# Will this change to a Trainium2 kernel pass its check?

The kernel runs 3 model parts in a row (persimmon, moonl, qwen317) on the 8 cores of one Trainium2 chip. It is written with Tile and Bass and kept as a source tree under src/, which a build step joins into one file. The check builds it, runs it in the instruction-level simulator with the race detector on, and compares the outputs with a reference. The source before the change passes.

## The change

~~~diff
--- a/src/common/tables.py
+++ b/src/common/tables.py
@@ -6,18 +6,20 @@
 OUT_OF_SIGHT = -1e30
 SEL = 80
 SWAP = 2 * P + 2 * SEL + 16
-def build(job):
-    nc, m = job.nc, job.mem
+def load(job):
     table = np.zeros((P, 3 * P + 2 * SEL + 16), np.float32)
     table[:, :P] = np.eye(P)
     table[:, P : 2 * P] = np.where(np.arange(P)[:, None] >= np.arange(P)[None, :], 0.0, OUT_OF_SIGHT)
     table[np.arange(P), 2 * P + SEL + np.arange(P) % 16] = 1.0
     table[np.arange(P), SWAP + (np.arange(P) ^ 32)] = 1.0
-    source = nc.inline_tensor(table, name="tables")
+    source = job.nc.inline_tensor(table, name="tables")
+    batch = Batch(job, job.act, "tables_landed")
+    batch.load(job.mem.table32[:], source[:, :])
+    job.table_landed = batch.landed()
+def cast(job):
+    m = job.mem
     job.touch(m.table32, m.table16)
-    batch = Batch(job, job.act, "tables_landed")
-    batch.load(m.table32[:], source[:, :])
-    hold(job.dve, batch.landed())
+    hold(job.dve, job.table_landed)
     job.tables_ready = job.V.tick(job.dve.tensor_copy(m.table16[:], m.table32[:]))
     job.ident = m.table16[:, :P]
     job.causal = m.table16[:, P : 2 * P]
--- a/src/persimmon/attention.py
+++ b/src/persimmon/attention.py
@@ -2,7 +2,7 @@
 from src.persimmon.config import HEAD, HEADS
 class View:
     prefix, heads, chunks, chunks_a_step = "p_", HEADS, 4, 1
-    fillers = {0: 3, 1: 2, 2: 2, 3: 2, 4: 2, 5: 1, 6: 1}
+    fillers = {0: 2, 1: 1, 4: 10, 5: 1, 6: 1}
     def __init__(self, job):
         self.job, self.mem = job, job.mem
         self.operands = [job.mem.qkT], [job.mem.v], [job.mem.wo]
--- a/src/persimmon/norm_in.py
+++ b/src/persimmon/norm_in.py
@@ -28,7 +28,7 @@
     hold(job.act, job.norm_cols_ready)
     block = lambda k: src[:].rearrange("p (c k) -> p k c", k=BLOCKS)[:, k, :]
     gain, bias = (lambda k: m.norm_cols[:, 0, k : k + 1]), (lambda k: m.norm_cols[:, 1, k : k + 1])
-    marks, _ = flip_rows(job, block, ROWS, BLOCKS, banks, out, gain, bias, (normed,))
+    marks, _ = flip_rows(job, block, ROWS, BLOCKS, banks, out, gain, bias, (normed, job.tables_ready))
     job.result([out], marks)
 def arrange(job, half):
     m, marks = job.mem, []
--- a/src/persimmon/opening.py
+++ b/src/persimmon/opening.py
@@ -15,9 +15,9 @@
                 plan.load_own_rows(job, half, j, batch)
         self.own = [[b.landed()] for b in batches]
         plan.load_inputs(job)
-        tables.build(job)
-        self.rows = Batch(job, job.act, "rows_landed")
-        plan.load_rows(job, self.rows)
+        tables.load(job)
+        self.rows, self.angles = Batch(job, job.act, "rows_landed"), Batch(job, job.act, "angles_landed")
+        plan.load_rows(job, self.rows, self.angles)
         job.act.preload_act_table_set("natural_log_exp_and_others")
         norms.constants(job)
         job.v_marks, job.qkT_marks = [None] * 6, [None] * 6
@@ -26,12 +26,13 @@
         job, m = self.job, self.mem
         normed = norm_in.norm_half(job, half, self.own[half])
         if not half:
+            tables.cast(job)
             norm_in.columns(job)
         job.pe_ready = job.tables_ready
         norm_in.flip_half(job, half, normed, m.banks[4:6] if half else m.banks[6:8])
     def spread(self, vectors):
         tables.vectors(self.job, vectors)
-        spread_rows(self.job, self.rows.landed(), self.mem.banks[2:4])
+        spread_rows(self.job, self.rows.landed(), self.angles.landed(), self.mem.banks[2:4])
         turn_tables(self.job)
     def arrange(self, half):
         marks = norm_in.arrange(self.job, half)
@@ -49,9 +50,11 @@
         self.rotation.finish(self.sets[t])
     def flip(self, t, bank):
         self.rotation.flip(t, self.sets[t], self.mem.banks[bank])
-    def projections(self, tiles):
+    def projections(self, tiles, vectors):
         for t in tiles:
             self.all(t)
+            if t == 0:
+                self.spread(vectors)
             if t == 1:
                 self.arrange(1)
             self.begin(t)
--- a/src/persimmon/plan.py
+++ b/src/persimmon/plan.py
@@ -74,7 +74,7 @@
             w = ins[f"persimmon_w_{n}"].rearrange("(p k) c -> p k c", k=16)
             ks = slice(8 * part, 8 * part + 8)
             job.wqkv_marks[part].append(load(m.wqkv[:, j, ks, :], w[:, ks, :]))
-def load_rows(job, batch):
+def load_rows(job, batch, angles):
     m, ins, at = job.mem, job.ins, 0
     job.touch(m.small_rows, m.angles)
     for n in ("b_q", "b_k", "b_v", "g_qn", "g_kn"):
@@ -82,7 +82,7 @@
         batch.load(m.small_rows[:, at : at + src.shape[1]], src)
         at += src.shape[1]
     for j, n in enumerate(("cos", "sin")):
-        batch.load(m.angles[:, j], ins[f"persimmon_{n}"].rearrange("(t p) c -> p t c", p=128))
+        angles.load(m.angles[:, j], ins[f"persimmon_{n}"].rearrange("(t p) c -> p t c", p=128))
 def load_weights(job, after):
     m, ins, load = job.mem, job.ins, job.stream.load
     job.touch(m.wo, m.wup, m.wdn)
--- a/src/persimmon/rotate.py
+++ b/src/persimmon/rotate.py
@@ -5,7 +5,7 @@
 Op, Act = mybir.AluOpType, mybir.ActivationFunctionType
 AX = mybir.AxisListType
 PARTS = ((slice(0, TURN), slice(TURN, 2 * TURN), -1.0), (slice(TURN, 2 * TURN), slice(0, TURN), 1.0))
-def spread_rows(job, landed, banks):
+def spread_rows(job, landed, angles_landed, banks):
     m, pe = job.mem, job.pe
     job.touch(m.ones, m.small_rows, m.qkv_bias, m.head_gain, *(b.pair for b in banks))
     job.ones_ready = job.V.tick(job.dve.memset(m.ones[:], 1.0))
@@ -18,11 +18,12 @@
     job.act.activation(m.qkv_bias[:, 512:], banks[1].f32[:, :256], Act.Copy)
     gains = m.head_gain[:].rearrange("p j e -> p (j e)")
     banks[1].free = job.A.tick(job.act.activation(gains, banks[1].f32[:, 256:384], Act.Copy))
-    job.spread_marks = [banks[0].free, banks[1].free, landed]
+    job.spread_marks = [banks[0].free, banks[1].free]
+    job.angles_landed = angles_landed
 def tables(job):
     m, pool, G = job.mem, job.pool, job.G
     job.touch(m.turn_a, m.turn_b, m.angles, m.head_gain)
-    hold(pool, *job.spread_marks)
+    hold(pool, *job.spread_marks, job.angles_landed)
     cos, sin = m.angles[:, 0], m.angles[:, 1]
     for j, scale in ((0, SCALE), (1, 1.0)):
         every = lambda cut: m.head_gain[:, j, cut].unsqueeze(1).broadcast_to([128, TILES, cut.stop - cut.start])
--- a/src/schedule.py
+++ b/src/schedule.py
@@ -34,9 +34,8 @@
             opening.norm(1)
         x.gather(m.first1[:], m.flipped1[:])
     with job.section():
-        opening.spread(p_plan.VECTORS + m_plan.VECTORS + q_plan.VECTORS)
         opening.arrange(0)
-        opening.projections(range(5))
+        opening.projections(range(5), p_plan.VECTORS + m_plan.VECTORS + q_plan.VECTORS)
         steps = p_attention.begin(job).tiles(range(6), sender(job))
         advance(steps, 2)
         opening.all(5)
~~~

## Review

This look at src/schedule.py asks in which order the sections call the opening, spread, arrange, projections and the attention steps around line 34.

~~~text
$ cat -n src/schedule.py | sed -n '1,80p'
1	from src.common.attend import advance, finish
2	from src.moonl import attention as m_attention
3	from src.moonl import config as m_config
4	from src.moonl import enter as m_enter
5	from src.moonl import middle as m_middle
6	from src.moonl import mlp as m_mlp
7	from src.moonl import plan as m_plan
8	from src.moonl import project as m_project
9	from src.moonl import tail as m_tail
10	from src.persimmon import attention as p_attention
11	from src.persimmon import middle as p_middle
12	from src.persimmon import mlp as p_mlp
13	from src.persimmon import opening as p_opening
14	from src.persimmon import plan as p_plan
15	from src.persimmon import tail as p_tail
16	from src.qwen317 import attend as q_attend
17	from src.qwen317 import enter as q_enter
18	from src.qwen317 import finish as q_finish
19	from src.qwen317 import plan as q_plan
20	from src.qwen317 import prepare as q_prepare
21	from src.qwen317 import project as q_project
22	def numbered(m, name, numbers):
23	    return [getattr(m, f"{name}{i}") for i in numbers]
24	def sender(job):
25	    return lambda tile: getattr(job.mem, f"send{tile % 3}")
26	def persimmon_opening(job):
27	    m, x = job.mem, job.exchange
28	    with x.block([m.first0[:], m.first1[:]], sends=2):
29	        with job.section():
30	            opening = p_opening.Opening(job)
31	            opening.norm(0)
32	        x.gather(m.first0[:], m.flipped0[:])
33	        with job.section():
34	            opening.norm(1)
35	        x.gather(m.first1[:], m.flipped1[:])
36	    with job.section():
37	        opening.spread(p_plan.VECTORS + m_plan.VECTORS + q_plan.VECTORS)
38	        opening.arrange(0)
39	        opening.projections(range(5))
40	        steps = p_attention.begin(job).tiles(range(6), sender(job))
41	        advance(steps, 2)
42	        opening.all(5)
43	        m_plan.load_projections(job, [opening.full[5]])
44	        opening.begin(5)
45	        advance(steps, 1)
46	        opening.finish(4)
47	        opening.flip(3, 7)
48	        advance(steps, 2)
49	        opening.flip(4, 7)
50	        advance(steps, 1)
51	        opening.finish(5)
52	        advance(steps, 2)
53	        opening.flip(5, 7)
54	        opening.close(7)
55	    return opening.own, steps
56	def persimmon_attention_up(job, own, steps):
57	    m, x = job.mem, job.exchange
58	    received = numbered(m, "recv", range(6))
59	    if True:
60	        for t in range(6):
61	            if t == 4:
62	                with job.section():
63	                    advance(steps, 1)
64	                    normed = p_middle.norm_rows(job, 0, own[0], m.ring(0, 1, 7))
65	                    p_middle.flip_half(job, 0, normed, (m.banks[0], m.banks[1]))
66	                x.gather(m.gathered0[:], m.flipped0[:])
67	            with job.section():
68	                _, rows, copies = finish(steps)
69	                job.result([rows], copies)
70	            x.scatter(received[t][:], rows[:])
71	        assert next(steps, None) is None
72	        up = p_mlp.Up(job)
73	        with job.section():
74	            up.blocks(0, range(0, 1))
75	            normed = p_middle.norm_rows(job, 1, own[1], m.ring(6, 7))
76	            up.blocks(0, range(1, 4))
77	            p_middle.flip_half(job, 1, normed, (m.banks[4], m.banks[5]))
78	        x.gather(m.gathered1[:], m.flipped1[:])
79	        with job.section():
80	            up.blocks(0, range(4, 8))
~~~

The schedule shows spread at line 37 ahead of arrange(0) at 38 and projections at 39, inside one section; arrange, begin and attention follow. This look at src/persimmon/opening.py asks what projections, all, begin and arrange do, and in what order.

~~~text
$ cat -n src/persimmon/opening.py | sed -n '1,80p'
1	from src.common import norms, tables
2	from src.common.stream import Batch
3	from src.persimmon import norm_in, plan
4	from src.persimmon.qkv import project
5	from src.persimmon.rotate import Rotation, spread_rows
6	from src.persimmon.rotate import tables as turn_tables
7	class Opening:
8	    def __init__(self, job):
9	        m = self.mem = job.mem
10	        self.job = job
11	        job.touch(m.rows0, m.rows1)
12	        batches = [Batch(job, engine, f"own_rows{half}") for half, engine in enumerate((job.sp, job.act))]
13	        for j in range(3):
14	            for half, batch in enumerate(batches):
15	                plan.load_own_rows(job, half, j, batch)
16	        self.own = [[b.landed()] for b in batches]
17	        plan.load_inputs(job)
18	        tables.build(job)
19	        self.rows = Batch(job, job.act, "rows_landed")
20	        plan.load_rows(job, self.rows)
21	        job.act.preload_act_table_set("natural_log_exp_and_others")
22	        norms.constants(job)
23	        job.v_marks, job.qkT_marks = [None] * 6, [None] * 6
24	        self.rotation, self.sets, self.full, self.flipped = Rotation(job), {}, {}, {}
25	    def norm(self, half):
26	        job, m = self.job, self.mem
27	        normed = norm_in.norm_half(job, half, self.own[half])
28	        if not half:
29	            norm_in.columns(job)
30	        job.pe_ready = job.tables_ready
31	        norm_in.flip_half(job, half, normed, m.banks[4:6] if half else m.banks[6:8])
32	    def spread(self, vectors):
33	        tables.vectors(self.job, vectors)
34	        spread_rows(self.job, self.rows.landed(), self.mem.banks[2:4])
35	        turn_tables(self.job)
36	    def arrange(self, half):
37	        marks = norm_in.arrange(self.job, half)
38	        if half:
39	            plan.load_weights(self.job, marks[-2:])
40	            plan.load_bias_rows(self.job)
41	        self.flipped.update(dict.fromkeys(range(3 * half, 3 * half + 3), marks))
42	    def banks(self, t):
43	        return (self.mem.banks[7], self.mem.banks[6]) if t == 5 else (self.mem.banks[t % 3], self.mem.banks[3 + t % 3])
44	    def all(self, t):
45	        self.full[t] = project(self.job, t, self.flipped[t], *self.banks(t))
46	    def begin(self, t):
47	        self.sets[t] = self.rotation.begin(t, self.full[t], *self.banks(t))
48	    def finish(self, t):
49	        self.rotation.finish(self.sets[t])
50	    def flip(self, t, bank):
51	        self.rotation.flip(t, self.sets[t], self.mem.banks[bank])
52	    def projections(self, tiles):
53	        for t in tiles:
54	            self.all(t)
55	            if t == 1:
56	                self.arrange(1)
57	            self.begin(t)
58	            if t:
59	                self.finish(t - 1)
60	            if t > 1:
61	                self.flip(t - 2, 6 + t % 2)
62	    def close(self, bank):
63	        tables.columns(self.job, self.mem.banks[bank])
64	        self.job.result([self.mem.hT], [self.sets[5].flipped])
~~~

The schedule also left open what spread writes. This look at src/persimmon/rotate.py asks which banks, tiles and waits spread_rows and tables use, and which readers depend on spread_marks.

~~~text
$ cat -n src/persimmon/rotate.py | sed -n '1,80p'
1	from concourse import mybir
2	from src.common.norms import inverse_root
3	from src.common.order import Ring, hold
4	from src.persimmon.config import EPS, HEAD, SCALE, TILES, TURN
5	Op, Act = mybir.AluOpType, mybir.ActivationFunctionType
6	AX = mybir.AxisListType
7	PARTS = ((slice(0, TURN), slice(TURN, 2 * TURN), -1.0), (slice(TURN, 2 * TURN), slice(0, TURN), 1.0))
8	def spread_rows(job, landed, banks):
9	    m, pe = job.mem, job.pe
10	    job.touch(m.ones, m.small_rows, m.qkv_bias, m.head_gain, *(b.pair for b in banks))
11	    job.ones_ready = job.V.tick(job.dve.memset(m.ones[:], 1.0))
12	    hold(pe, job.ones_ready, landed)
13	    pe.matmul(banks[0].f32, m.ones[:1, :], m.small_rows[:, :512], start=True, stop=True)
14	    full = job.P.tick(pe.matmul(banks[1].f32[:, :384], m.ones[:1, :], m.small_rows[:, 512:], start=True, stop=True))
15	    hold(job.dve, full)
16	    banks[0].free = job.V.tick(job.dve.tensor_copy(m.qkv_bias[:, :512], banks[0].f32))
17	    hold(job.act, full)
18	    job.act.activation(m.qkv_bias[:, 512:], banks[1].f32[:, :256], Act.Copy)
19	    gains = m.head_gain[:].rearrange("p j e -> p (j e)")
20	    banks[1].free = job.A.tick(job.act.activation(gains, banks[1].f32[:, 256:384], Act.Copy))
21	    job.spread_marks = [banks[0].free, banks[1].free, landed]
22	def tables(job):
23	    m, pool, G = job.mem, job.pool, job.G
24	    job.touch(m.turn_a, m.turn_b, m.angles, m.head_gain)
25	    hold(pool, *job.spread_marks)
26	    cos, sin = m.angles[:, 0], m.angles[:, 1]
27	    for j, scale in ((0, SCALE), (1, 1.0)):
28	        every = lambda cut: m.head_gain[:, j, cut].unsqueeze(1).broadcast_to([128, TILES, cut.stop - cut.start])
29	        rest = slice(2 * TURN, HEAD)
30	        for to, other, sign in PARTS:
31	            pool.tensor_tensor(m.turn_a[:, :, j, to], cos, every(to), Op.mult)
32	            last = G.tick(pool.tensor_tensor(m.turn_b[:, :, j, to], sin, every(other), Op.mult))
33	            hold(pool, last)
34	            last = G.tick(pool.tensor_scalar(m.turn_b[:, :, j, to], m.turn_b[:, :, j, to], sign * scale, None, Op.mult))
35	        last = G.tick(pool.tensor_copy(m.turn_a[:, :, j, rest], every(rest)))
36	        if scale != 1.0:
37	            hold(pool, last)
38	            last = G.tick(pool.tensor_scalar(m.turn_a[:, :, j, :], m.turn_a[:, :, j, :], scale, None, Op.mult))
39	    job.turn_ready = last
40	class Scratch:
41	    def __init__(self, m, i):
42	        self.qk, self.turned, self.squares = (getattr(m, f"{n}{i}") for n in ("qk", "turned", "squares"))
43	        self.crossed, self.qkr, self.sums = (getattr(m, f"{n}{i}") for n in ("crossed", "qkr", "qk_sums"))
44	        self.squared = self.reduced = self.summed = self.flipped = self.ready = None
45	class Rotation:
46	    def __init__(self, job):
47	        self.job, self.sets = job, Ring([Scratch(job.mem, i) for i in range(2)])
48	    def begin(self, t, full, qk_bank, v_bank):
49	        job, m, s = self.job, self.job.mem, self.sets.next()
50	        dve, act, pool = job.dve, job.act, job.pool
51	        job.touch(m.qkv_bias, m.v, m.turn_a, m.turn_b, qk_bank.pair, v_bank.pair)
52	        job.touch(s.qk, s.turned, s.squares, s.crossed)
53	        hold(dve, full, s.squared, s.summed, *job.spread_marks)
54	        flat = s.qk[:].rearrange("p h e -> p (h e)")
55	        qk = qk_bank.free = job.V.tick(dve.tensor_tensor(flat, qk_bank.f32, m.qkv_bias[:, :512], Op.add))
56	        hold(act, qk, s.reduced)
57	        s.squared = job.A.tick(act.activation(s.squares[:], s.qk[:], Act.Square))
58	        v_bank.free = job.V.tick(dve.tensor_tensor(m.v[:, t, :], v_bank.f32[:, :256], m.qkv_bias[:, 512:], Op.add))
59	        job.v_marks[t] = v_bank.free
60	        four = lambda ap: ap.rearrange("p (j h) e -> p j h e", j=2)
61	        spread = lambda ap: ap.unsqueeze(2).broadcast_to([128, 2, 4, ap.shape[-1]])
62	        hold(pool, qk, job.turn_ready, s.ready)
63	        turned = job.G.tick(pool.tensor_tensor(four(s.turned[:]), four(s.qk[:]), spread(m.turn_a[:, t]), Op.mult))
64	        for to, other, _ in PARTS:
65	            crossed = four(s.crossed[:, :, to])
66	            last = job.G.tick(pool.tensor_tensor(crossed, four(s.qk[:, :, other]), spread(m.turn_b[:, t, :, to]), Op.mult))
67	        hold(pool, turned, last)
68	        both = s.turned[:, :, : 2 * TURN]
69	        s.summed = job.G.tick(pool.tensor_tensor(both, both, s.crossed[:], Op.add))
70	        return s
71	    def finish(self, s):
72	        job, dve = self.job, self.job.dve
73	        sums, scale = s.sums[:, :8], s.sums[:, 8:]
74	        job.touch(s.sums, s.qkr, s.squares, s.turned)
75	        hold(dve, s.squared)
76	        s.reduced = job.V.tick(dve.tensor_reduce(sums, s.squares[:], AX.X, Op.add))
77	        ready = inverse_root(job, scale, sums, 1.0 / HEAD, EPS, s.reduced)
78	        hold(dve, ready, s.summed, s.flipped)
79	        out = s.qkr[:].rearrange("p (h e) -> p h e", h=8)
80	        spread = scale.unsqueeze(2).broadcast_to([128, 8, HEAD])
~~~

The schedule did not show how the tables are loaded. This look at src/common/tables.py asks what build holds, what vectors does, and which tiles its casts and transposes use.

~~~text
$ cat -n src/common/tables.py | sed -n '1,60p'
1	import numpy as np
2	from src.common.arena import BF16, F32
3	from src.common.order import hold
4	from src.common.stream import Batch
5	P = 128
6	OUT_OF_SIGHT = -1e30
7	SEL = 80
8	SWAP = 2 * P + 2 * SEL + 16
9	def build(job):
10	    nc, m = job.nc, job.mem
11	    table = np.zeros((P, 3 * P + 2 * SEL + 16), np.float32)
12	    table[:, :P] = np.eye(P)
13	    table[:, P : 2 * P] = np.where(np.arange(P)[:, None] >= np.arange(P)[None, :], 0.0, OUT_OF_SIGHT)
14	    table[np.arange(P), 2 * P + SEL + np.arange(P) % 16] = 1.0
15	    table[np.arange(P), SWAP + (np.arange(P) ^ 32)] = 1.0
16	    source = nc.inline_tensor(table, name="tables")
17	    job.touch(m.table32, m.table16)
18	    batch = Batch(job, job.act, "tables_landed")
19	    batch.load(m.table32[:], source[:, :])
20	    hold(job.dve, batch.landed())
21	    job.tables_ready = job.V.tick(job.dve.tensor_copy(m.table16[:], m.table32[:]))
22	    job.ident = m.table16[:, :P]
23	    job.causal = m.table16[:, P : 2 * P]
24	def adder(job, tile, rows):
25	    start = 2 * P + SEL - 16 * tile
26	    return job.mem.table16[:, start : start + rows]
27	def swap(job):
28	    return job.mem.table16[:, SWAP : SWAP + P]
29	def vectors(job, names):
30	    m, at, first = job.mem, 0, {}
31	    job.touch(m.vec_rows)
32	    batch = Batch(job, job.act, "vectors_landed")
33	    for name in names:
34	        src = job.ins[name]
35	        n = src.shape[0] // P
36	        batch.load(m.vec_rows[at : at + n, :], src.rearrange("(n p) -> n p", p=P))
37	        first[name], at = at, at + n
38	    job.vec_first, job.vec_count, job.vec_landed = first, at, batch.landed()
39	def columns(job, bank):
40	    m, n = job.mem, job.vec_count
41	    job.touch(m.vec_rows, m.vec_cols, bank.pair)
42	    hold(job.pe, job.tables_ready, job.vec_landed, bank.free)
43	    flipped = job.P.tick(job.pe.transpose(bank.b16[:, :n], m.vec_rows[:n, :], job.ident[:n, :n]))
44	    hold(job.dve, flipped)
45	    bank.free = job.cols_ready = job.V.tick(job.dve.tensor_copy(m.vec_cols[:, :n], bank.b16[:, :n]))
46	def column(job, name, k):
47	    at = job.vec_first[name] + k
48	    return job.mem.vec_cols[:, at : at + 1]
~~~

The lines showed that Opening.banks gives tile 0 the banks 0 and 3 (line 43), while spread takes banks 2 and 3 (line 34); the change puts spread between all(0) and begin(0), so bank 3 may be overwritten. Other suspects are table32's later touch, the split landing marks, and engine order. Lines 44 and 45 of opening.py left open what project writes. This look at src/persimmon/qkv.py asks which bank the q, k and v products of tile 0 go to, and which waits stand on them.

~~~text
$ cat -n src/persimmon/qkv.py | sed -n '1,60p'
1	from src.common.order import hold
2	from src.persimmon.config import BLOCKS, COLS
3	def project(job, t, flipped, qk_bank, v_bank):
4	    m, pe = job.mem, job.pe
5	    job.touch(m.hT, m.wqkv, qk_bank.pair, v_bank.pair)
6	    hold(pe, qk_bank.free, v_bank.free)
7	    for k in range(BLOCKS):
8	        hold(pe, flipped[k])
9	        if k % 8 == 0:
10	            hold(pe, *job.wqkv_marks[k // 8])
11	        rows, first, last = m.hT[:, k, 128 * t : 128 * t + 128], k == 0, k == BLOCKS - 1
12	        pe.matmul(qk_bank.f32, rows, m.wqkv[:, 0:2, k, :], start=first, stop=last)
13	        end = pe.matmul(v_bank.f32[:, :COLS], rows, m.wqkv[:, 2, k, :], start=first, stop=last)
14	    return job.P.tick(end)
~~~

Lines 27 to 31 of opening.py left open who uses tables_ready inside the norm. This look at src/persimmon/norm_in.py asks which engines wait there.

~~~text
$ cat -n src/persimmon/norm_in.py | sed -n '1,60p'
1	from concourse import mybir
2	from src.common.flip import flip_rows
3	from src.common.norms import layer_stats
4	from src.common.order import hold
5	from src.persimmon.config import BLOCKS, EPS
6	Op, Act = mybir.AluOpType, mybir.ActivationFunctionType
7	ROWS = 48
8	ON_ACT = (2, 5, 8, 11, 14)
9	def columns(job):
10	    m = job.mem
11	    job.touch(m.norm_cols16, m.norm_cols)
12	    hold(job.dve, *job.norm_cols_marks)
13	    job.norm_cols_ready = job.V.tick(job.dve.tensor_copy(m.norm_cols[:], m.norm_cols16[:]))
14	def norm_half(job, half, arrived):
15	    m, dve = job.mem, job.dve
16	    x, out = getattr(m, f"rows{half}"), getattr(m, f"normed{half}")
17	    job.touch(x, out, m.room)
18	    hold(dve, *arrived)
19	    parts = [x[:, 512 * i : 512 * i + 512] for i in range(4)]
20	    mean, scale, ready = layer_stats(job, parts, EPS, m.room[:ROWS, :])
21	    hold(dve, ready)
22	    return job.V.tick(dve.tensor_scalar(out[:], x[:], mean, scale, Op.subtract, Op.mult))
23	def flip_half(job, half, normed, banks):
24	    m = job.mem
25	    src, out = getattr(m, f"normed{half}"), getattr(m, f"flipped{half}")
26	    job.touch(src, m.norm_cols)
27	    hold(job.dve, job.norm_cols_ready)
28	    hold(job.act, job.norm_cols_ready)
29	    block = lambda k: src[:].rearrange("p (c k) -> p k c", k=BLOCKS)[:, k, :]
30	    gain, bias = (lambda k: m.norm_cols[:, 0, k : k + 1]), (lambda k: m.norm_cols[:, 1, k : k + 1])
31	    marks, _ = flip_rows(job, block, ROWS, BLOCKS, banks, out, gain, bias, (normed,))
32	    job.result([out], marks)
33	def arrange(job, half):
34	    m, marks = job.mem, []
35	    src = getattr(m, f"first{half}")
36	    job.touch(m.hT)
37	    for k in range(BLOCKS):
38	        dst = m.hT[:, k, 384 * half : 384 * half + 384].rearrange("p (t r i) -> p r t i", t=3, r=8)
39	        part = src[:, :, k, :].rearrange("p r (t i) -> p r t i", i=16)
40	        if k in ON_ACT:
41	            marks.append(job.A.tick(job.act.activation(dst, part, Act.Copy)))
42	        else:
43	            marks.append(job.V.tick(job.dve.tensor_copy(dst, part)))
44	    job.result([src], [marks[-1], marks[-2]])
45	    return marks
~~~

The printed lines show that project (qkv.py lines 12 and 13) writes tile 0's v sums into bank 3 and spread_rows writes 384 columns of the same bank from line 14 of rotate.py. Line 3 of rotate.py named src/common/order.py for hold. This look asks how hold and tick order engines.

~~~text
$ cat -n src/common/order.py | sed -n '1,40p'
1	from typing import NamedTuple
2	class Mark(NamedTuple):
3	    sem: object
4	    n: int
5	class Clock:
6	    def __init__(self, tc, name):
7	        self.sem, self.n = tc.alloc_semaphore(name), 0
8	    def tick(self, inst):
9	        inst.then_inc(self.sem, 1)
10	        self.n += 1
11	        return Mark(self.sem, self.n)
12	def hold(engine, *marks):
13	    for m in marks:
14	        if m is not None:
15	            engine.wait_ge(m.sem, m.n)
16	class Ring:
17	    def __init__(self, items):
18	        self.items, self.k = list(items), 0
19	    def next(self):
20	        self.k += 1
21	        return self.items[(self.k - 1) % len(self.items)]
22	class Slot:
23	    def __init__(self, t):
24	        self.t, self.free = t, None
~~~

Line 4 of tables.py named src/common/stream.py for Batch. This look asks which semaphore each Batch counts on, and whether the two batches for rows and angles can meet each other's increments.

~~~text
$ cat -n src/common/stream.py | sed -n '1,40p'
1	from src.common.order import Mark, hold
2	class Stream:
3	    def __init__(self, job, depth):
4	        self.job, self.depth, self.count = job, depth, 0
5	        self.sems = [job.tc.alloc_semaphore(f"load{i}") for i in range(depth)]
6	    def load(self, dst, src, after=()):
7	        sp, lap, sem = self.job.sp, self.count // self.depth, self.sems[self.count % self.depth]
8	        if lap:
9	            sp.wait_ge(sem, 16 * lap)
10	        hold(sp, *after)
11	        sp.dma_start(dst, src).then_inc(sem, 16)
12	        self.count += 1
13	        return Mark(sem, 16 * lap + 16)
14	class Batch:
15	    def __init__(self, job, engine, name):
16	        self.engine, self.sem, self.count = engine, job.tc.alloc_semaphore(name), 0
17	    def load(self, dst, src):
18	        self.engine.dma_start(dst, src).then_inc(self.sem, 16)
19	        self.count += 1
20	    def landed(self):
21	        return Mark(self.sem, 16 * self.count)
~~~

Those lines showed that each Batch owns a semaphore. The printed lines did not show where touch is defined. This look asks where touch, section and result are defined.

~~~text
$ grep -rnE 'def (touch|section|result|ring|sem)|alloc_sem|semaphore' src
src/common/arena.py:32:    def ring(self, *numbers):
src/common/stream.py:5:        self.sems = [job.tc.alloc_semaphore(f"load{i}") for i in range(depth)]
src/common/stream.py:16:        self.engine, self.sem, self.count = engine, job.tc.alloc_semaphore(name), 0
src/common/order.py:7:        self.sem, self.n = tc.alloc_semaphore(name), 0
src/common/job.py:13:        self.early, self.late = tc.alloc_semaphore("section_open"), tc.alloc_semaphore("section_result")
src/common/job.py:19:    def section(self):
src/common/job.py:27:    def touch(self, *tensors):
src/common/job.py:32:    def result(self, tensors, marks):
~~~

norm_in.py line 31 showed the transposes made through flip_rows. This look at src/common/flip.py asks which engine waits on the marks that flip_half passes, and who reads job.ident.

~~~text
$ cat -n src/common/flip.py | sed -n '1,50p'
1	from concourse import mybir
2	from src.common.order import hold
3	Op, Act = mybir.AluOpType, mybir.ActivationFunctionType
4	def flip_rows(job, block, rows, blocks, banks, out, gain, bias=None, wait=()):
5	    pe, half, marks = job.pe, (blocks + 1) // 2, []
6	    job.touch(job.mem.table16)
7	    hold(pe, *wait)
8	    for which, bank in enumerate(banks):
9	        ks = range(half) if which == 0 else range(half, blocks)
10	        job.touch(bank.pair)
11	        hold(pe, bank.free)
12	        for at, k in enumerate(ks):
13	            last = pe.transpose(bank.b16[:, rows * at : rows * at + rows], block(k), job.ident[:rows, :rows])
14	        full = job.P.tick(last)
15	        hold(job.dve if which else job.act, full)
16	        for at, k in enumerate(ks):
17	            piece = bank.b16[:, rows * at : rows * at + rows]
18	            if which == 0:
19	                last = job.act.activation(out[:, k, :], piece, Act.Identity, bias=bias(k) if bias else 0.0, scale=gain(k))
20	            elif bias:
21	                last = job.dve.tensor_scalar(out[:, k, :], piece, gain(k), bias(k), Op.mult, Op.add)
22	            else:
23	                last = job.dve.tensor_scalar(out[:, k, :], piece, gain(k), None, Op.mult)
24	        bank.free = (job.V if which else job.A).tick(last)
25	        marks.append(bank.free)
26	    return marks, full
~~~

flip.py line 13 showed that transposes read job.ident, and opening.py line 30 that pe_ready is set from tables_ready. The search showed that touch sits in src/common/job.py. This look asks what touch and section do and whether table32 must be touched before its load.

~~~text
$ cat -n src/common/job.py | sed -n '1,60p'
1	from contextlib import contextmanager
2	from src.common.arena import Arena
3	from src.common.exchange import Exchange
4	from src.common.order import Clock, hold
5	from src.common.stream import Stream
6	class Job:
7	    def __init__(self, tc, ins, outs):
8	        self.tc, self.nc, self.ins, self.outs = tc, tc.nc, ins, outs
9	        nc = tc.nc
10	        self.pe, self.dve, self.act, self.pool, self.sp = nc.tensor, nc.vector, nc.scalar, nc.gpsimd, nc.sync
11	        self.P, self.V, self.A, self.G = (Clock(tc, f"{n}_count") for n in ("pe", "dve", "act", "pool"))
12	        self.mem = Arena(nc)
13	        self.early, self.late = tc.alloc_semaphore("section_open"), tc.alloc_semaphore("section_result")
14	        self.stream = Stream(self, depth=12)
15	        self.exchange = Exchange(self)
16	        self.rank, self.rank_on_act = self.sp.partition_id(), self.act.partition_id()
17	        self.done, self.results = None, []
18	    @contextmanager
19	    def section(self):
20	        self.done, self.results = {(self.early, 1): [], (self.late, 1): []}, []
21	        with self.tc.tile_critical(done=self.done):
22	            self.pe.nop().then_inc(self.early, 1)
23	            yield
24	            hold(self.pool, *self.results)
25	            self.pool.nop().then_inc(self.late, 1)
26	        self.done = None
27	    def touch(self, *tensors):
28	        listed = self.done[self.early, 1]
29	        for t in tensors:
30	            if all(t.name != x.name for x in listed):
31	                listed.append(t[:])
32	    def result(self, tensors, marks):
33	        self.done[self.late, 1] += [t[:] for t in tensors]
34	        self.results += marks
~~~

job.py lines 27 to 31 showed that touch only lists tensors for the section, so table32's later touch in the same section leaves the list equal. The hazard that fires is bank 3: project's v sums for tile 0 are replaced by spread_rows before begin(0) reads them. Open is what the check reports for the changed kernel, and whether the tolerance catches one wrong v tile.

## Verdict

1. The change moves spread from before arrange(0) to between all(0) and begin(0), splits the table load from its cast, splits rows from angles, and changes fillers.
2. Bank 3 fires. Opening.banks (opening.py 43) gives tile 0 banks 0 and 3; qkv.py 13 puts the v sums into bank 3. spread takes banks[2:4], and rotate.py 14 writes 384 columns of bank 3 with start=True. Before, spread came first and project held bank.free. Now begin(0) (rotate.py 58) reads columns 0 to 255 there, which hold the b_v row, so v of tile 0 is twice the bias.
3. No race there: both writes are on the tensor engine in program order, and begin holds spread_marks, which follow the second write (lines 14 to 21, 53). The bank is written, so no bad read.
4. Tables: touch only lists tensors (job.py 27-31), and cast stays in the first section. The cast holds the load's mark; flip_rows now holds tables_ready on the tensor engine. Closed.
5. Angles: each Batch has its own semaphore (stream.py 16); the pool holds it before rotate.py 31. The tensor engine holds the rows mark. Closed.
6. Deadlock: the memset follows arrange(0) on the vector engine, and project needs the arrange and weight marks and the free marks of its banks (qkv.py 6). No cycle seen.
7. Open: the tolerance was not read; a wrong v tile likely exceeds it.

Forecast: wrong values.

## The check

~~~text
tile_stack_persimmon_moonl_qwen317.py: 39 modules, 1836 lines
Relative error of output 0 in the simulator: 2.760e-01
Relative error of output 1 in the simulator: 4.195e-01
Relative error of output 2 in the simulator: 1.863e-01
E   AssertionError: relative error 2.760038e-01 > 2e-2 in output 0
E   assert 0.27600375872123867 < 0.02
1 failed
~~~

## Finding the cause

The check failed on values: output 0 has relative error 0.276 against a limit of 0.02, and no race or deadlock was printed, which answers that the tolerance does catch the wrong tile. This look at the changed src/persimmon/opening.py asks for the exact present lines of spread, banks and projections.

~~~text
$ cat -n src/persimmon/opening.py | sed -n '22,67p'
22	        norms.constants(job)
23	        job.v_marks, job.qkT_marks = [None] * 6, [None] * 6
24	        self.rotation, self.sets, self.full, self.flipped = Rotation(job), {}, {}, {}
25	    def norm(self, half):
26	        job, m = self.job, self.mem
27	        normed = norm_in.norm_half(job, half, self.own[half])
28	        if not half:
29	            tables.cast(job)
30	            norm_in.columns(job)
31	        job.pe_ready = job.tables_ready
32	        norm_in.flip_half(job, half, normed, m.banks[4:6] if half else m.banks[6:8])
33	    def spread(self, vectors):
34	        tables.vectors(self.job, vectors)
35	        spread_rows(self.job, self.rows.landed(), self.angles.landed(), self.mem.banks[2:4])
36	        turn_tables(self.job)
37	    def arrange(self, half):
38	        marks = norm_in.arrange(self.job, half)
39	        if half:
40	            plan.load_weights(self.job, marks[-2:])
41	            plan.load_bias_rows(self.job)
42	        self.flipped.update(dict.fromkeys(range(3 * half, 3 * half + 3), marks))
43	    def banks(self, t):
44	        return (self.mem.banks[7], self.mem.banks[6]) if t == 5 else (self.mem.banks[t % 3], self.mem.banks[3 + t % 3])
45	    def all(self, t):
46	        self.full[t] = project(self.job, t, self.flipped[t], *self.banks(t))
47	    def begin(self, t):
48	        self.sets[t] = self.rotation.begin(t, self.full[t], *self.banks(t))
49	    def finish(self, t):
50	        self.rotation.finish(self.sets[t])
51	    def flip(self, t, bank):
52	        self.rotation.flip(t, self.sets[t], self.mem.banks[bank])
53	    def projections(self, tiles, vectors):
54	        for t in tiles:
55	            self.all(t)
56	            if t == 0:
57	                self.spread(vectors)
58	            if t == 1:
59	                self.arrange(1)
60	            self.begin(t)
61	            if t:
62	                self.finish(t - 1)
63	            if t > 1:
64	                self.flip(t - 2, 6 + t % 2)
65	    def close(self, bank):
66	        tables.columns(self.job, self.mem.banks[bank])
67	        self.job.result([self.mem.hT], [self.sets[5].flipped])
~~~

The lines show spread still taking banks 2 and 3 at line 35, run at line 57 between all(0) and begin(0), while line 44 gives tile 0 banks 0 and 3. This patch is to find out whether moving spread to banks 1 and 2, which tiles 1 and 2 use only later, restores the values.

The check names relative error 0.276 in output 0 against a limit of 0.02, with 0.4195 and 0.1863 in outputs 1 and 2. The change calls spread at opening.py line 57, after all(0) and before begin(0). By line 44, tile 0 keeps its q and k sums in bank 0 and its v sums in bank 3. Line 35 hands spread_rows banks[2:4], and its second matmul writes 384 columns of bank 3 with start=True. That write follows project on the tensor engine, so the v sums are gone in every run without a race. begin(0) then adds the v bias to the first 256 columns of bank 3, which hold the same bias row, and stores twice the bias as v of tile 0. Attention carries this on, likely into the later outputs as well.

~~~diff
--- a/src/persimmon/opening.py
+++ b/src/persimmon/opening.py
@@ -32,7 +32,7 @@
         norm_in.flip_half(job, half, normed, m.banks[4:6] if half else m.banks[6:8])
     def spread(self, vectors):
         tables.vectors(self.job, vectors)
-        spread_rows(self.job, self.rows.landed(), self.angles.landed(), self.mem.banks[2:4])
+        spread_rows(self.job, self.rows.landed(), self.angles.landed(), self.mem.banks[1:3])
         turn_tables(self.job)
     def arrange(self, half):
         marks = norm_in.arrange(self.job, half)
~~~

The check likely passes. Banks 1 and 2 hold no sums of tile 0, the norm flips use banks 4 to 7, and project(1) and project(2) hold the free marks that spread_rows sets on banks 1 and 2. All three outputs likely return below 0.02.

~~~text
tile_stack_persimmon_moonl_qwen317.py: 39 modules, 1836 lines
Relative error of output 0 in the simulator: 3.856e-03
Relative error of output 1 in the simulator: 5.331e-03
Relative error of output 2 in the simulator: 5.075e-03
1 passed
~~~

## Why

In the changed src/persimmon/opening.py, projections calls spread between all(0) and begin(0). Opening.banks gives tile 0 banks 0 and 3, so project puts its v sums into bank 3. spread_rows in src/persimmon/rotate.py, handed banks[2:4], then writes 384 columns of bank 3 with start=True, also on the tensor engine, and begin(0) reads the v bias row there instead of the sums. begin(0) holds spread_marks, so it reads after that write. The check failed at relative error 0.276 in output 0; with banks[1:3] as the one edit, it passed at 0.003856. Here the kernel failed where spread_rows wrote bank 3 between project's write and begin's read of tile 0, and held where it wrote that bank before project or not at all.

Read before the verdict: src/schedule.py:1-80, src/persimmon/opening.py:1-80, src/persimmon/rotate.py:1-80, src/common/tables.py:1-60, src/persimmon/qkv.py:1-60, src/persimmon/norm_in.py:1-60, src/common/order.py:1-40, src/common/stream.py:1-40, src/common/flip.py:1-50, src/common/job.py:1-60.
